# Will this change to a Trainium2 kernel pass its check?

The kernel runs 3 model parts in a row (gptneo, yuan, nllbd) on the 8 cores of one Trainium2 chip. It is written with Tile and Bass and kept as a source tree under src/, which a build step joins into one file. The check builds it, runs it in the instruction-level simulator with the race detector on, and compares the outputs with a reference. The source before the change passes.

## The change

~~~diff
--- a/src/schedule.py
+++ b/src/schedule.py
@@ -54,37 +54,40 @@
     values.close(core, 1)
     values.send(core)
     prepare.rows(core, 0)
-    warm.run(core, 3, "warm", core.mem["y_v1"][:, 0, :])
+    warm.run(core, 5, "warm", core.mem["y_v1"][:, 0, :])
     output.run(core, 0)
     norms.send(core, 0, core.mem["y1_own"][:, 0:128], core.mem["y1_own"][:, 0:128])
 def decode(core):
     mem = core.mem
     w = mem["n_w_qkv"].rearrange("p r n -> p (r n)")[:, 0:512]
     stream.issue(core, core.nc.scalar, nllbd.late(core, "a"), nllbd.W_O)
+    warm.run(core, 8, "n_rowp", w)
     norms.project(core, 0)
     total.clear(core)
     queries.run(core, 0)
     attend.run(core, 0)
     prepare.rows(core, 1)
     output.run(core, 1)
+    warm.run(core, 4, "n_pt0", w)
     residual.add(core, 0)
     norms.send(core, 1, mem["n_x"], mem["n_x_bf"])
     residual.keep(core, 0)
     stream.issue(core, core.nc.scalar, nllbd.late(core, "c"), nllbd.W_CO)
     sources.values(core)
+    warm.run(core, 4, "n_pt0", w)
     norms.project(core, 1)
     output.send(core)
     queries.run(core, 1)
     attend.run(core, 1)
     prepare.rows(core, 2)
-    warm.run(core, 1, "warm", w)
+    warm.run(core, 2, "warm", w)
     residual.add(core, 1)
     norms.send(core, 2, mem["n_x"], mem["n_x_bf"])
     residual.keep(core, 1)
     exchange.settle(core, "n_y1")
 def finish(core):
     w = core.mem["n_w_qkv"].rearrange("p r n -> p (r n)")[:, 0:512]
-    warm.run(core, 9, "warm", w)
+    warm.run(core, 8, "warm", w)
     norms.project(core, 2)
     ffn.run(core)
     warm.run(core, 9, "n_rowp", w)
~~~

## Review

The diff changes the arguments of warm.run and adds three calls with the tile names n_rowp and n_pt0. The question here is where warm.run is defined and which calls in src/ name it.

~~~text
$ grep -rnE 'warm\.run|def run\(core, (n|count)|n_pt0|n_rowp|"warm"' src
src/nllbd/prepare.py:16:    w, ps, cols = mem[("n_w_qkv", "n_w_cq", "n_w_up")[i]], mem["n_rowp"][:, : WIDTH[site]], slice(COL[site], COL[site] + WIDTH[site])
src/nllbd/attend.py:31:    act.copy(mem["n_pT"][:, 0, : BLOCKS[i], :], mem["n_pt0"][:, : BLOCKS[i], :]).then_inc(sem["n_pte"], 1)
src/schedule.py:33:    warm.run(core, 16, "y_sc0", mem["y_k0"][:, 0, :])
src/schedule.py:57:    warm.run(core, 3, "warm", core.mem["y_v1"][:, 0, :])
src/schedule.py:80:    warm.run(core, 1, "warm", w)
src/schedule.py:87:    warm.run(core, 9, "warm", w)
src/schedule.py:90:    warm.run(core, 9, "n_rowp", w)
src/common/warm.py:3:def run(core, n, bank, data):
src/common/arena.py:123:    "n_rowp": (6, (512,), F32),
src/common/arena.py:128:    "warm": (5, (512,), F32),
~~~

The grep gave src/common/warm.py line 3 as the definition, the old calls at src/schedule.py lines 33, 57, 80, 87 and 90, and the bank entries of n_rowp and warm at src/common/arena.py lines 123 and 128. The question here is what warm.run writes and on which engine.

~~~text
$ cat -n src/common/warm.py | sed -n '1,30p'
1	from src.common.arena import PSUM
2	from src.common.types import F32
3	def run(core, n, bank, data):
4	    pe, mem = core.nc.tensor, core.mem
5	    out = mem.in_bank(PSUM[bank][0], (512,), F32)
6	    for _ in range(n):
7	        pe.matmul(out, mem["ident"], data, start=True, stop=True)
~~~

The same grep pointed to src/common/arena.py lines 123 and 128 for the banks. The question here is which PSUM bank and shape each tile has, n_pt0 among them, and who shares a bank.

~~~text
$ cat -n src/common/arena.py | sed -n '85,150p'
85	    "vrow": (R8 + 38 * KB + 512, (128,), BF),
86	    "mask": (R8 + 38 * KB + 768, (128,), BF),
87	    "ident": (R8 + 39 * KB, (128,), BF),
88	    "ones": (R8 + 39 * KB + 256, (128,), BF),
89	    "cs": (R8 + 39 * KB + 512, (2, 64), BF),
90	    "vec": (R8 + 40 * KB, (96,), F32),
91	    "vec_bf": (R8 + 40 * KB + 384, (96,), BF),
92	    "small": (R8 + 40 * KB + 576, (40,), F32),
93	    "half": (R8 + 40 * KB + 736, (1,), F32),
94	    "gown": (R8 + 40 * KB + 768, (3,), F32),
95	}
96	SBUF = REGIONS | GPTNEO | YUAN | NLLBD | KEPT
97	PSUM = {
98	    "vec_p": (7, (96,), BF),
99	    "cs_p": (7, (128,), F32),
100	    **{f"t{i}": (i, (4, 128), BF) for i in range(4)},
101	    **{f"g_dn{i}": (i, (2, 256), F32) for i in range(4)},
102	    **{f"g_up{i}": (4 + i, (4, 128), F32) for i in range(2)},
103	    "g_y0": (6, (256,), F32),
104	    **{f"y_kt{i}": ((4, 5, 7)[i], (2, 512), BF) for i in range(3)},
105	    "y_qk": (6, (4, 2, 64), F32),
106	    "y_v": (0, (256,), F32),
107	    "y_tp": (1, (6, 128), BF),
108	    "y_sn": (1, (2, 128), F32),
109	    "y_pn": (1, (128,), F32),
110	    **{f"y_sc{i}": (2 + i, (4, 4, 32), F32) for i in range(2)},
111	    **{f"y_mx{i}": ((0, 6)[i], (128,), F32) for i in range(2)},
112	    **{f"y_y1{c}": ((2, 5)[c], (128,), F32) for c in range(2)},
113	    "n_u0": (0, (256,), F32),
114	    "n_u1": (4, (256,), F32),
115	    "n_mx": (0, (128,), F32),
116	    "n_payp": (1, (128,), BF),
117	    "n_qp": (1, (128,), BF),
118	    "n_kp": (5, (128,), BF),
119	    **{f"n_htp{c}": ((1, 5)[c], (2, 128), BF) for c in range(2)},
120	    **{f"n_sc{h}": (2 + h, (384,), F32) for h in range(2)},
121	    **{f"n_dn{h}": (2 + h, (512,), F32) for h in range(2)},
122	    **{f"n_pt{h}": (4 + h, (3, 128), BF) for h in range(2)},
123	    "n_rowp": (6, (512,), F32),
124	    **{f"n_memp{c}": ((4, 5, 7)[c], (8, 128), BF) for c in range(3)},
125	    "n_memk": (5, (384,), F32),
126	    "n_memv": (6, (3, 128), F32),
127	    "n_y": (7, (128,), F32),
128	    "warm": (5, (512,), F32),
129	}
~~~

The file src/common/warm.py lines 4-7 shows matmuls on nc.tensor with start=True over 512 F32 columns of a bank, with no semaphore wait in those lines; src/common/arena.py puts n_pt0, n_u1, g_up0 and n_memp0 in bank 4, n_rowp in bank 6, warm in bank 5. The question here is what stands around each changed call in src/schedule.py.

~~~text
$ cat -n src/schedule.py | sed -n '1,80p'
1	from src.common import consts, exchange, stream, vectors, warm
2	from src.gptneo import down, norm, reduce, up
3	from src.gptneo import plan as gptneo
4	from src.nllbd import attend, ffn, prepare, queries, residual, sources
5	from src.nllbd import norm as norms
6	from src.nllbd import plan as nllbd
7	from src.nllbd import reduce as total
8	from src.yuan import keys, output, project, rotary, scores, softmax, values
9	from src.yuan import plan as yuan
10	SEMS = consts.NAMES + stream.RING_NAMES + vectors.NAMES + gptneo.SEMS + yuan.SEMS + nllbd.SEMS
11	REMOTE = nllbd.REMOTE
12	SLOTS = exchange.SLOTS + gptneo.SLOTS + yuan.SLOTS + nllbd.SLOTS
13	def run(core):
14	    gptneo.load_input(core)
15	    vectors.load(core)
16	    mem, sync = core.mem, core.nc.sync
17	    stream.issue(core, sync, gptneo.stream(core), gptneo.UP)
18	    stream.issue(core, sync, yuan.stream(core, sync.partition_id(), nllbd.sources(core), nllbd.projections(core)), gptneo.END)
19	    consts.build(core)
20	    norm.run(core)
21	    pid = core.nc.gpsimd.partition_id()
22	    gptneo.own_input(core, pid)
23	    vectors.own_gains(core, pid)
24	    consts.build_late(core)
25	    up.run(core)
26	    vectors.spread_turns(core)
27	    down.run(core)
28	    reduce.send_parts(core)
29	    keys.transpose(core, range(0, 8))
30	    reduce.run(core)
31	    output.residual(core, pid)
32	    keys.transpose(core, range(8, 16))
33	    warm.run(core, 16, "y_sc0", mem["y_k0"][:, 0, :])
34	    project.run(core)
35	    rotary.turn(core)
36	    rotary.flip(core)
37	    prepare.columns(core)
38	    for n in range(16, 32):
39	        scores.cached(core, 0, [2 * n - 32, 2 * n - 31])
40	        keys.transpose(core, [n])
41	    scores.new(core)
42	    rotary.expand(core, 1)
43	    softmax.run(core, 0)
44	    scores.cached(core, 1, range(16))
45	    softmax.new_value(core, 0)
46	    sources.flip(core)
47	    scores.cached(core, 1, range(16, 32))
48	    sources.keys(core)
49	    values.run(core, 0, range(2))
50	    softmax.run(core, 1)
51	    values.close(core, 0)
52	    softmax.new_value(core, 1)
53	    values.run(core, 1, range(3))
54	    values.close(core, 1)
55	    values.send(core)
56	    prepare.rows(core, 0)
57	    warm.run(core, 3, "warm", core.mem["y_v1"][:, 0, :])
58	    output.run(core, 0)
59	    norms.send(core, 0, core.mem["y1_own"][:, 0:128], core.mem["y1_own"][:, 0:128])
60	def decode(core):
61	    mem = core.mem
62	    w = mem["n_w_qkv"].rearrange("p r n -> p (r n)")[:, 0:512]
63	    stream.issue(core, core.nc.scalar, nllbd.late(core, "a"), nllbd.W_O)
64	    norms.project(core, 0)
65	    total.clear(core)
66	    queries.run(core, 0)
67	    attend.run(core, 0)
68	    prepare.rows(core, 1)
69	    output.run(core, 1)
70	    residual.add(core, 0)
71	    norms.send(core, 1, mem["n_x"], mem["n_x_bf"])
72	    residual.keep(core, 0)
73	    stream.issue(core, core.nc.scalar, nllbd.late(core, "c"), nllbd.W_CO)
74	    sources.values(core)
75	    norms.project(core, 1)
76	    output.send(core)
77	    queries.run(core, 1)
78	    attend.run(core, 1)
79	    prepare.rows(core, 2)
80	    warm.run(core, 1, "warm", w)
~~~

The same arena lines leave open who still uses n_rowp and bank 4 when the new matmuls run; the first grep placed a user of n_rowp at src/nllbd/prepare.py line 16. The question here is which engines write and read it there and with which waits.

~~~text
$ cat -n src/nllbd/prepare.py | sed -n '1,50p'
1	from src.common.stream import RING, RING_NAMES
2	from src.common.vectors import ROWS, WIDTHS, first
3	from src.nllbd.config import BIAS, COL, SITES, WIDTH
4	from src.nllbd.plan import W_CQ, W_QKV, W_UP
5	def columns(core):
6	    pool, mem, sem = core.nc.gpsimd, core.mem, core.sem
7	    pool.wait_ge(sem["y_qkv"], 2)
8	    for s in SITES:
9	        for j, v in enumerate("gb"):
10	            at = first(ROWS, f"nllbd_{v}_{s}")
11	            vec = mem["vec_bf"][:, at : at + 8].unsqueeze(2).to_broadcast([128, 8, 64])
12	            pool.tensor_copy(mem[f"n_gb_{s}"][:, :, j, :], vec).then_inc(sem["n_gb"], 1)
13	def rows(core, i):
14	    pe, act, dve, mem, sem = core.nc.tensor, core.nc.scalar, core.nc.vector, core.mem, core.sem
15	    site = SITES[i]
16	    w, ps, cols = mem[("n_w_qkv", "n_w_cq", "n_w_up")[i]], mem["n_rowp"][:, : WIDTH[site]], slice(COL[site], COL[site] + WIDTH[site])
17	    for load in (range(W_QKV, W_QKV + 3), [W_CQ], [W_UP])[i]:
18	        pe.wait_ge(sem[RING_NAMES[load % RING]], 16 * (load // RING + 1))
19	    pe.wait_ge(sem["n_gb"], 6)
20	    pe.wait_ge(sem["y_mix"], 2)
21	    pe.wait_ge(sem["n_rowa"], i)
22	    pe.wait_ge(sem["n_rowv"], i)
23	    pe.wait_ge(sem["n_meme"], (4, 4, 5)[i])
24	    b = first(WIDTHS, BIAS[site])
25	    for r in range(8):
26	        if r == 7:
27	            pe.matmul(ps[64:128], mem["ones"][0:1, 0:64], mem["brow"][0:1, b : b + WIDTH[site]], start=False, stop=False)
28	        gb = mem[f"n_gb_{site}"][:, r].rearrange("p v c -> p (v c)")
29	        x = pe.matmul(ps, gb, w[:, r, :], start=r == 0, stop=r == 7)
30	    x.then_inc(sem["n_rows"], 1)
31	    for eng, half, j, done in ((act, ps[0:64], 0, "n_rowa"), (dve, ps[64:128], 1, "n_rowv")):
32	        eng.wait_ge(sem["n_rows"], i + 1)
33	        for to in (slice(0, 64), slice(64, 128)):
34	            out = mem["n_rows"][to, j, cols]
35	            x = act.copy(out, half) if eng is act else dve.tensor_copy(out, half)
36	        x.then_inc(sem[done], 1)
~~~

The arena lines put n_pt0 in bank 4, and the first grep placed a scalar-side copy of n_pt0 at src/nllbd/attend.py line 31. The question here is which instructions write and read n_pt0 and the score banks, and which semaphores order them.

~~~text
$ cat -n src/nllbd/attend.py | sed -n '1,70p'
1	from src.common.exchange import gather
2	from src.common.softmax import exponentials, shares
3	from src.common.types import FREE
4	from src.nllbd.config import BLOCKS
5	def run(core, i):
6	    nc, mem, sem = core.nc, core.mem, core.sem
7	    pe, act, dve, pool = nc.tensor, nc.scalar, nc.vector, nc.gpsimd
8	    n, kT, small = 128 * BLOCKS[i], mem[("n_kT", "n_ckT")[i]], mem["small"]
9	    value = (lambda c: mem["n_out"][:, 256:384]) if i == 0 else (lambda c: mem["n_cv"][:, c, :])
10	    pe.wait_ge(sem["n_flipe"], (2, 3)[i])
11	    if i == 1:
12	        pe.wait_ge(sem["n_meme"], 5)
13	    for h in range(2):
14	        hs = slice(64 * h, 64 * h + 64)
15	        pe.matmul(mem[f"n_sc{h}"][:, :n], mem["n_qT"][hs, :], kT[hs, :], start=i == 1, stop=True).then_inc(sem["n_sc"], 1)
16	    for h in range(2):
17	        dve.wait_ge(sem["n_sc"], 2 * i + h + 1)
18	        dve.reduce_max(small[:, 32 + h : 33 + h], mem[f"n_sc{h}"][:, :n], FREE, negate=True).then_inc(sem["n_max"], 1)
19	    for h in range(2):
20	        act.wait_ge(sem["n_max"], 2 * i + h + 1)
21	        exponentials(core, mem["n_p"][:, h, :n], mem[f"n_sc{h}"][:, :n], small[:, 32 + h : 33 + h], 1.0, small[:, 34 + h : 35 + h]).then_inc(sem["n_exp"], 1)
22	    for h in range(2):
23	        dve.wait_ge(sem["n_exp"], 2 * i + h + 1)
24	        part = (mem["n_pb"][:, h, :n], mem["n_p"][:, h, :n])
25	        shares(core, [part], small[:, 34 + h : 35 + h], small[:, 36 + h : 37 + h], "n_prob", 4 * i + 2 * h)
26	        pe.wait_ge(sem["n_prob"], 4 * i + 2 * h + 2)
27	        for c in range(BLOCKS[i]):
28	            x = pe.transpose(mem[f"n_pt{h}"][:, c, :], mem["n_pb"][:, h, 128 * c : 128 * c + 128], mem["ident"])
29	        x.then_inc(sem["n_pt"], 1)
30	    act.wait_ge(sem["n_pt"], 2 * i + 1)
31	    act.copy(mem["n_pT"][:, 0, : BLOCKS[i], :], mem["n_pt0"][:, : BLOCKS[i], :]).then_inc(sem["n_pte"], 1)
32	    dve.wait_ge(sem["n_pt"], 2 * i + 2)
33	    dve.tensor_copy(mem["n_pT"][:, 1, : BLOCKS[i], :], mem["n_pt1"][:, : BLOCKS[i], :]).then_inc(sem["n_ptv"], 1)
34	    pe.wait_ge(sem["n_post"], (4, 6)[i])
35	    for h in range(2):
36	        hs = slice(64 * h, 64 * h + 64)
37	        pe.wait_ge(sem[("n_pte", "n_ptv")[h]], i + 1)
38	        for c in range(BLOCKS[i]):
39	            x = pe.matmul(mem["n_mx"][hs, :], value(c)[:, hs], mem["n_pT"][:, h, c, :], start=c == 0, stop=c == BLOCKS[i] - 1)
40	    x.then_inc(sem["n_mix"], 1)
41	    act.wait_ge(sem["n_mix"], i + 1)
42	    if i == 1:
43	        act.wait_ge(sem["sent"], 96)
44	    act.copy(mem["n_mix_own"], mem["n_mx"]).then_inc(sem["n_mixe"], 1)
45	    pool.wait_ge(sem["n_mixe"], i + 1)
46	    gather(core, mem["n_mixes"], mem["n_mix_own"], ("n_mix_a", "n_mix_c")[i], "sent")
~~~

The file src/nllbd/prepare.py lines 29-36 shows matmuls into n_rowp, then act and dve reading its halves and raising n_rowa and n_rowv; src/nllbd/attend.py line 37 makes the PE wait for n_pte at i+1 after the copy of n_pt0. The new call on n_rowp comes after rows(0), output.run(0) and norms.send(0). The question here is whether output.run has a PE wait that follows both reads.

~~~text
$ cat -n src/yuan/output.py | sed -n '1,70p'
1	import concourse.bass as bass
2	from src.common import products
3	from src.common.exchange import ARRIVED, to_first
4	from src.common.stream import RING, RING_NAMES
5	from src.yuan.plan import W_O
6	def residual(core, pid):
7	    pool, mem, sem = core.nc.gpsimd, core.mem, core.sem
8	    pool.wait_ge(sem["g_y0_all"], ARRIVED)
9	    y0 = mem["y0"].rearrange("p r f -> p (r f)")
10	    for c in range(2):
11	        i = pool.tensor_copy(mem["y0_res"][:, c, :], y0[:, bass.ds(pid * 128 + 1024 * c, 128)])
12	    i.then_inc(sem["y_res"], 1)
13	def run(core, c):
14	    pe, dve, mem, sem = core.nc.tensor, core.nc.vector, core.mem, core.sem
15	    acc, mix, w = mem[f"y_y1{c}"], mem["y_mix"], mem[f"y_w_o{c}"]
16	    i = W_O[c]
17	    pe.wait_ge(sem[RING_NAMES[i % RING]], 16 * (i // RING + 1))
18	    pe.wait_ge(sem["y_soft"], 16)
19	    pe.wait_ge(sem["n_ptv"], c)
20	    pe.wait_ge(sem["y_res"], 1)
21	    products.add(core, acc, [mem["y0_res"][:, c, :]], start=True)
22	    pe.wait_ge(sem["y_mixes"], ARRIVED)
23	    products.chain(core, acc, [(mix[:, k // 2, k % 2, :], w[:, k, :]) for k in range(16)], start=False).then_inc(sem["y_out"], 1)
24	    dve.wait_ge(sem["y_out"], c + 1)
25	    dve.tensor_copy(mem["y1_own"][:, 128 * c : 128 * c + 128], acc).then_inc(sem["y_y1"], 1)
26	def send(core):
27	    core.nc.gpsimd.wait_ge(core.sem["y_y1"], 2)
28	    to_first(core, core.mem["y1"], core.mem["y1_own"], "n_y1")
~~~

The schedule lines show norms.send before the new n_rowp call and norms.project just after it and after the last n_pt0 call; arena lines put n_u1 in bank 4. The question here is which PE waits norm.py holds, and whether n_u1 or another tile of bank 4 is read there.

~~~text
$ cat -n src/nllbd/norm.py | sed -n '1,70p'
1	from src.common import products
2	from src.common.exchange import ARRIVED, gather
3	from src.common.norm import aggregate
4	from src.common.types import ACT, ALU, F32
5	from src.nllbd.config import BEFORE, COL, EPS, PIECES, POSTS, SITES, US, WIDTH
6	def send(core, i, x, x_bf):
7	    nc, mem, sem = core.nc, core.mem, core.sem
8	    pe, act, dve, pool = nc.tensor, nc.scalar, nc.vector, nc.gpsimd
9	    pay = mem["n_pay"]
10	    for eng in (pe, dve):
11	        eng.wait_ge(*((sem["y_y1"], 1) if i == 0 else (sem["n_xc"], 2 * i - (eng is pe))))
12	    for eng in (act, dve):
13	        eng.wait_ge(sem["sent"], 16 * BEFORE[i])
14	    pe.transpose(mem["n_payp"], x_bf, mem["ident"]).then_inc(sem["n_payt"], 1)
15	    act.wait_ge(sem["gown"], 1)
16	    act.wait_ge(sem["n_payt"], i + 1)
17	    act.activation(pay[:, 0:128], mem["n_payp"], ACT.Copy, scale=mem["gown"][:, i : i + 1]).then_inc(sem["n_paye"], 1)
18	    dve.bn_stats(pay.bitcast(F32)[:, 64:70], x).then_inc(sem["n_pay"], 1)
19	    pool.wait_ge(sem["n_paye"], i + 1)
20	    pool.wait_ge(sem["n_pay"], i + 1)
21	    if i == 1:
22	        pool.wait_ge(sem["n_clear"], 2)
23	    gather(core, mem["n_got"].bitcast(F32), pay.bitcast(F32), f"n_pay_{SITES[i]}", "sent")
24	def project(core, i):
25	    nc, mem, sem = core.nc, core.mem, core.sem
26	    pe, dve = nc.tensor, nc.vector
27	    site = SITES[i]
28	    got, small, u, z = mem["n_got"], mem["small"], (mem["n_u0"], mem["n_u1"]), mem["n_z"]
29	    w, rows = mem[("n_w_qkv", "n_w_cq", "n_w_up")[i]], mem["n_rows"][:, :, COL[site] : COL[site] + WIDTH[site]]
30	    dve.wait_ge(sem[f"n_pay_{site}"], ARRIVED)
31	    aggregate(core, got.bitcast(F32)[:, :, 64:70], small[:, 16:18], EPS, small[:, 18:20], "n_stat", 3 * i)
32	    pe.wait_ge(sem[f"n_pay_{site}"], ARRIVED)
33	    dve.wait_ge(sem["n_rowa"], i + 1)
34	    dve.wait_ge(sem["n_rowv"], i + 1)
35	    for j, (a, b) in enumerate(PIECES[i]):
36	        at = POSTS[i] + 2 * j
37	        products.chain(core, u[j][:, : b - a], [(got[:, r, 0:128], w[:, r, a:b]) for r in range(8)]).then_inc(sem["n_u"], 1)
38	        dve.wait_ge(sem["n_u"], US[i] + j + 1)
39	        dve.scalar_tensor_tensor(z[:, a:b], rows[:, 0, a:b], small[:, 16:17], u[j][:, : b - a], ALU.mult, ALU.subtract, reverse1=True).then_inc(sem["n_post"], 1)
40	        dve.wait_ge(sem["n_post"], at + 1)
41	        dve.wait_ge(sem["n_stat"], 3 * i + 3)
42	        dve.scalar_tensor_tensor(mem["n_out"][:, a:b], z[:, a:b], small[:, 19:20], rows[:, 1, a:b], ALU.mult, ALU.add).then_inc(sem["n_post"], 1)
~~~

The arena lines put n_u1, n_memk, n_memv and two of the three n_memp tiles in the banks at issue (4, 5 and 6), n_u0 in bank 0 and n_y in bank 7, and the schedule puts the two new n_pt0 calls before residual.add(0) and after sources.values. The question here is which lines in src/nllbd use these tiles, and which wait for or raise n_meme, n_rowa and n_rowv.

~~~text
$ grep -rnE 'n_u[01{]|n_memp|n_memk|n_memv|n_meme|n_memf|n_memt|n_rowa|n_rowv|n_htp|n_y"|"n_w_qkv"|def |pe\.wait_ge' src/nllbd
src/nllbd/norm.py:6:def send(core, i, x, x_bf):
src/nllbd/norm.py:24:def project(core, i):
src/nllbd/norm.py:28:    got, small, u, z = mem["n_got"], mem["small"], (mem["n_u0"], mem["n_u1"]), mem["n_z"]
src/nllbd/norm.py:29:    w, rows = mem[("n_w_qkv", "n_w_cq", "n_w_up")[i]], mem["n_rows"][:, :, COL[site] : COL[site] + WIDTH[site]]
src/nllbd/norm.py:32:    pe.wait_ge(sem[f"n_pay_{site}"], ARRIVED)
src/nllbd/norm.py:33:    dve.wait_ge(sem["n_rowa"], i + 1)
src/nllbd/norm.py:34:    dve.wait_ge(sem["n_rowv"], i + 1)
src/nllbd/queries.py:4:def run(core, i):
src/nllbd/queries.py:8:        pe.wait_ge(sem["mask"], 2)
src/nllbd/queries.py:11:    pe.wait_ge(sem["n_post"], (2, 6)[i])
src/nllbd/reduce.py:5:def run(core):
src/nllbd/reduce.py:8:    acc, at = mem["n_y"], first(WIDTHS, "nllbd_b_down")
src/nllbd/reduce.py:9:    pe.wait_ge(sem["n_xc"], 4)
src/nllbd/reduce.py:12:    pe.wait_ge(sem["n_x"], 2)
src/nllbd/reduce.py:14:    pe.wait_ge(sem["n_parts"], ARRIVED)
src/nllbd/reduce.py:22:def clear(core):
src/nllbd/sources.py:4:def flip(core):
src/nllbd/sources.py:6:    pe.wait_ge(sem[RING_NAMES[MEM % RING]], 16 * (MEM // RING + 1))
src/nllbd/sources.py:7:    pe.wait_ge(sem["y_kta"], 11)
src/nllbd/sources.py:8:    pe.wait_ge(sem["y_ktv"], 21)
src/nllbd/sources.py:12:            x = pe.transpose(mem[f"n_memp{c}"][:, r, :], mem["n_mem"][:, c, r::8], mem["ident"])
src/nllbd/sources.py:15:        act.copy(mem["n_memT"][:, :, c, :], mem[f"n_memp{c}"]).then_inc(sem["n_meme"], 1)
src/nllbd/sources.py:16:def keys(core):
src/nllbd/sources.py:18:    pe.wait_ge(sem[RING_NAMES[W_CK % RING]], 16 * (W_CK // RING + 1))
src/nllbd/sources.py:19:    pe.wait_ge(sem["n_meme"], 3)
src/nllbd/sources.py:21:        pe.matmul(mem["n_memk"], mem["n_w_ck"][:, r, :], mem["n_memT"][:, r].rearrange("p c t -> p (c t)"), start=r == 0, stop=False)
src/nllbd/sources.py:23:    pe.matmul(mem["n_memk"], mem["brow"][0:1, at : at + 128], mem["ones"][0:1, 0:1].to_broadcast([1, 384]), start=False, stop=True).then_inc(sem["n_mem"], 1)
src/nllbd/sources.py:25:    act.copy(mem["n_ckT"], mem["n_memk"]).then_inc(sem["n_meme"], 1)
src/nllbd/sources.py:26:def values(core):
src/nllbd/sources.py:28:    pe.wait_ge(sem[RING_NAMES[W_CV % RING]], 16 * (W_CV // RING + 1))
src/nllbd/sources.py:29:    pe.wait_ge(sem["n_meme"], 4)
src/nllbd/sources.py:30:    pe.wait_ge(sem["n_rowa"], 2)
src/nllbd/sources.py:31:    pe.wait_ge(sem["n_rowv"], 2)
src/nllbd/sources.py:35:            pe.matmul(mem["n_memv"][:, c, :], mem["n_memT"][:, r, c, :], mem["n_w_cv"][:, r, :], start=c == 0 and r == 0, stop=False, skip_group_check=True)
src/nllbd/sources.py:36:        x = pe.matmul(mem["n_memv"][:, c, :], mem["ones"][0:1, :], mem["brow"][0:1, at : at + 128], start=False, stop=True, skip_group_check=True)
src/nllbd/sources.py:39:    act.copy(mem["n_cv"], mem["n_memv"]).then_inc(sem["n_meme"], 1)
src/nllbd/plan.py:4:SEMS = ["n_gb", "n_rows", "n_rowa", "n_rowv", "n_mem", "n_meme", "n_pay", "n_payt", "n_paye", "n_payc", "n_stat", "n_u", "n_post"]
src/nllbd/plan.py:12:def rows(core, n):
src/nllbd/plan.py:14:def sources(core):
src/nllbd/plan.py:17:def projections(core):
(72 lines in all)
~~~

The src/yuan/output.py lines 17-22 and norm.py lines 10-14 show the PE waiting for a weight load, y_soft, n_ptv, y_res, y_mixes and y_y1, with y_y1 raised by dve; none of these names n_rowa. sources.values line 30-31 waits at 2. The question here is what stands between run and decode, and who else handles y_y1, y_mixes and n_rowa across src/.

~~~text
$ grep -rnE 'decode\(|schedule\.|in_bank|"n_rowa"|"n_rowv"|"y_y1"|"y_mixes"|"y_soft"|"y_res"|barrier|detect|tile_critical|critical' src
src/main.py:17:    core = Core(tc, ins, schedule.SEMS, schedule.REMOTE)
src/main.py:19:    with exchange.opened(core, schedule.SLOTS) as cc:
src/main.py:20:        core.open(cc, schedule.SLOTS)
src/main.py:21:        with tc.tile_critical(name="layers"):
src/main.py:22:            schedule.run(core)
src/main.py:23:        with tc.tile_critical(name="decode", sync_engine=EngineType.Pool):
src/main.py:24:            schedule.decode(core)
src/main.py:25:        with tc.tile_critical(name="finish", sync_engine=EngineType.Pool):
src/main.py:26:            schedule.finish(core)
src/main.py:27:        tc.no_sync_barrier()
src/nllbd/norm.py:11:        eng.wait_ge(*((sem["y_y1"], 1) if i == 0 else (sem["n_xc"], 2 * i - (eng is pe))))
src/nllbd/norm.py:33:    dve.wait_ge(sem["n_rowa"], i + 1)
src/nllbd/norm.py:34:    dve.wait_ge(sem["n_rowv"], i + 1)
src/nllbd/sources.py:30:    pe.wait_ge(sem["n_rowa"], 2)
src/nllbd/sources.py:31:    pe.wait_ge(sem["n_rowv"], 2)
src/nllbd/plan.py:4:SEMS = ["n_gb", "n_rows", "n_rowa", "n_rowv", "n_mem", "n_meme", "n_pay", "n_payt", "n_paye", "n_payc", "n_stat", "n_u", "n_post"]
src/nllbd/plan.py:20:    return loads + [(core.mem["n_w_cq"], rows(core, "cq"), [("y_mixes", ARRIVED)])]
src/nllbd/prepare.py:21:    pe.wait_ge(sem["n_rowa"], i)
src/nllbd/prepare.py:22:    pe.wait_ge(sem["n_rowv"], i)
src/nllbd/prepare.py:31:    for eng, half, j, done in ((act, ps[0:64], 0, "n_rowa"), (dve, ps[64:128], 1, "n_rowv")):
src/schedule.py:60:def decode(core):
src/common/warm.py:5:    out = mem.in_bank(PSUM[bank][0], (512,), F32)
src/common/memory.py:15:                self.placed[name] = self.in_bank(*PSUM[name])
src/common/memory.py:17:    def in_bank(self, bank, shape, dtype):
src/build.py:152:        return [x.decode() for x in lines]
src/yuan/output.py:12:    i.then_inc(sem["y_res"], 1)
src/yuan/output.py:18:    pe.wait_ge(sem["y_soft"], 16)
src/yuan/output.py:20:    pe.wait_ge(sem["y_res"], 1)
src/yuan/output.py:22:    pe.wait_ge(sem["y_mixes"], ARRIVED)
src/yuan/output.py:25:    dve.tensor_copy(mem["y1_own"][:, 128 * c : 128 * c + 128], acc).then_inc(sem["y_y1"], 1)
src/yuan/output.py:27:    core.nc.gpsimd.wait_ge(core.sem["y_y1"], 2)
src/yuan/values.py:9:        pe.wait_ge(sem["y_soft"], 8 * s + 8)
src/yuan/values.py:29:    gather(core, core.mem["y_mix"].rearrange("p r h b -> p r (h b)"), own, "y_mixes", "sent")
src/yuan/plan.py:4:SEMS += ["y_qx", "y_soft", "y_exp", "y_dg", "y_pv", "y_pn", "y_mx", "y_mix", "y_out", "y_y1", "y_res"]
src/yuan/plan.py:5:SLOTS = ["y_mixes"]
src/yuan/softmax.py:8:    at, soft = 8 * s, sem["y_soft"]
src/yuan/softmax.py:23:    shares(core, [(pb, p[:, 0:128]), (small[:, 8:9], p[:, 128:129])], small[:, 6:7], small[:, 7:8], "y_soft", at + 3)
src/yuan/softmax.py:34:    dve.wait_ge(sem["y_soft"], 8 * s + 8)
~~~

The PE wait for n_rowa at 1 (prepare.py line 21, in rows(1)) comes after the new call, and the listed lines show none between rows(0) and that call, so the act read of n_rowp rests on the boundary: src/main.py lines 21-24 put run and decode in two tile_critical sections, decode with Pool as sync_engine. The question here is which library lines define tile_critical and sync_engine, and how a section's entry and exit order the engines.

~~~text
$ grep -rnE 'sync_engine|def tile_critical|def .*critical' lib/concourse
(library or docs, not printed)
~~~

The library search showed the tile_critical stub at lines 849-851 of lib/concourse/tile_rust.pyi, with sync_engine optional, and a boundary-insertion stub at line 1127, but no rule of ordering. The question here is what the docs pages say about how entry to a critical section orders the engines with the section before.

~~~text
$ grep -rnE 'sync_engine|tile_critical|critical section|no_sync_barrier' docs
(library or docs, not printed)
~~~

The docs hits bear on the boundary question: docs/trainium-docs/programming-models/02-tile.md line 522 counts the entry of a critical section without done= among the places that serialize, and src/main.py lines 23 and 25 pass no done=. The entry code itself was not read. Does the changed kernel pass with eight matmuls on bank 6 after that entry?

## Verdict

1. The change adds discarded PE matmuls in banks 6 and 4 and alters counts in bank 5. warm.py 3-7 has no wait or increment, so no semaphore count moves.
2. Bank 6, the heaviest risk: prepare.rows(0) lets act and dve read n_rowp (prepare.py 31-36). The PE formerly waited for n_rowa and n_rowv at 1 in rows(1) (21-22); the new call precedes that. The dve read precedes y_y1, awaited by the PE (output.py 25, norm.py 11). No PE wait that was read, standing between rows(0) and the new call, covers the act read. The new call stands in section decode (main.py 23), behind only a stream.issue on nc.scalar; the section's entry without done= serializes, by 02-tile.md line 522. This likely orders the read first.
3. Bank 4, n_pt0: the PE waits for n_pte at attend.py 37 before both new calls. n_u1 is covered by n_post at 4 (attend.py 34), n_memp0 by n_meme at 4 (prepare.py 23). The next n_u1 write is on the PE too.
4. Bank 5: at line 80 n_pt1 is covered by n_ptv (attend.py 37) and n_memk by n_meme (prepare.py 23). The counts at lines 57, 80 and 87 change at existing places.
5. Open: the late loads of nllbd/plan.py were not read, so an overwrite of n_w_qkv beside the two bank 4 calls is not excluded. The old code still reads w at lines 80, 87 and 90, which makes it unlikely.
6. Outcome: likely passes.

Forecast: passes.

## The check

~~~text
tile_stack_gptneo_yuan_nllbd.py: 40 modules, 1171 lines
Relative error of output 0 in the simulator: 2.730e-03
Relative error of output 1 in the simulator: 3.998e-03
Relative error of output 2 in the simulator: 6.328e-03
1 passed
~~~

## What the pass rests on

The check printed a pass, and it does not show why; for the act read of n_rowp, no PE wait that was read stands between rows(0) and the new call to cover it. The grep placed the three sections at src/main.py lines 21-26. The question here is whether anything else stands between schedule.run and schedule.decode.

~~~text
$ cat -n src/main.py | sed -n '1,35p'
1	from concourse.mybir import EngineType
2	from src import schedule
3	from src.common import exchange
4	from src.common.core import Core
5	ALL = ("core_a", "core_b", "hbm")
6	def input_shard_spec():
7	    cols, rows, vec = (None, ALL), (ALL, None), (ALL,)
8	    spec = {"gptneo_w_up": cols, "gptneo_b_up": vec, "gptneo_b_down": vec, "gptneo_w_down": rows}
9	    spec |= {f"yuan_w_{n}": cols for n in "qkv"}
10	    spec |= {f"yuan_{n}_past": (None, ALL, None, None) for n in "kv"}
11	    for n in ("q", "k", "v", "o", "cq", "ck", "cv", "co", "up", "down"):
12	        spec[f"nllbd_w_{n}"] = rows if n == "down" else cols
13	        spec[f"nllbd_b_{n}"] = vec
14	    return spec
15	def tile_stack_gptneo_yuan_nllbd_kernel(tc, ins, outs):
16	    nc = tc.nc
17	    core = Core(tc, ins, schedule.SEMS, schedule.REMOTE)
18	    mem = core.mem
19	    with exchange.opened(core, schedule.SLOTS) as cc:
20	        core.open(cc, schedule.SLOTS)
21	        with tc.tile_critical(name="layers"):
22	            schedule.run(core)
23	        with tc.tile_critical(name="decode", sync_engine=EngineType.Pool):
24	            schedule.decode(core)
25	        with tc.tile_critical(name="finish", sync_engine=EngineType.Pool):
26	            schedule.finish(core)
27	        tc.no_sync_barrier()
28	    nc.sync.dma_start(outs[0][:, :], mem["y0"].rearrange("p r f -> p (r f)"))
29	    for c in range(2):
30	        half = outs[1][:, 1024 * c : 1024 * c + 1024].rearrange("p (r f) -> p r f", r=8)
31	        nc.sync.dma_start(half, mem["y1"][:, :, 128 * c : 128 * c + 128])
32	    nc.scalar.dma_start(outs[2][:, :], mem["y2"].rearrange("p r f -> p (r f)"))
~~~

The output.py lines 21-23 build the PE work through products.add and products.chain, whose bodies are not yet printed. The question here is whether these helpers hold a PE wait that could order the act read of n_rowp before a later matmul.

~~~text
$ cat -n src/common/products.py | sed -n '1,40p'
1	def chain(core, acc, pairs, start=True, stop=True):
2	    n = len(pairs)
3	    for i, (a, b) in enumerate(pairs):
4	        x = core.nc.tensor.matmul(acc, a, b, start=start and i == 0, stop=stop and i == n - 1)
5	    return x
6	def row(core, acc, bias, stop=False):
7	    return core.nc.tensor.matmul(acc, core.mem["ones"][0:1, :], bias, start=True, stop=stop)
8	def add(core, acc, terms, start=False, stop=False):
9	    return chain(core, acc, [(core.mem["ident"], t) for t in terms], start, stop)
~~~

The docs line 522 named the entry of a section as a serializing point, and lines 118-135 of the same page, docs/trainium-docs/programming-models/02-tile.md, treat sections without done=. The question here is what that page says the entry waits for and which engines it covers.

~~~text
$ cat -n docs/trainium-docs/programming-models/02-tile.md | sed -n '114,180p'
(library or docs, not printed)
~~~

src/main.py lines 21-24 show only the section boundary between the schedule calls, products.py holds no wait, and page 02-tile.md says of a section without done= that, by default, entering it holds back every engine used in its body until four or more kinds of work that Tile scheduled before it in the context are done, among them any instruction on which a later one waits, and that these engines are drained at the exit; GpSimd is the exception if tc.wait_critical_data_deps() is called in the body, since its wait then moves to that call. The page warns of waits that end too soon when the engine given as sync_engine= is absent from the body and is not SP; Pool is in the body of decode (attend.py 45). Does the race detector object once the same eight matmuls stand just before that boundary?

The boundary at src/main.py lines 21-24 should make the PE wait until act has finished its copies of n_rowp rows 0 to 63 (prepare.py 31-36). The patch moves the eight matmuls from decode to the end of schedule.run, with the same data and bank. There no PE wait that was read follows n_rowa at 1: y_y1, raised by dve at output.py 25 and awaited by the PE at norm.py 11, covers the dve copies but not those of act. The write of bank 6 should be reported as a data race with that read.

~~~diff
--- a/src/schedule.py
+++ b/src/schedule.py
@@ -57,11 +57,11 @@
     warm.run(core, 5, "warm", core.mem["y_v1"][:, 0, :])
     output.run(core, 0)
     norms.send(core, 0, core.mem["y1_own"][:, 0:128], core.mem["y1_own"][:, 0:128])
+    warm.run(core, 8, "n_rowp", core.mem["n_w_qkv"].rearrange("p r n -> p (r n)")[:, 0:512])
 def decode(core):
     mem = core.mem
     w = mem["n_w_qkv"].rearrange("p r n -> p (r n)")[:, 0:512]
     stream.issue(core, core.nc.scalar, nllbd.late(core, "a"), nllbd.W_O)
-    warm.run(core, 8, "n_rowp", w)
     norms.project(core, 0)
     total.clear(core)
     queries.run(core, 0)
~~~

The conflict is likely between a PE matmul from src/common/warm.py line 7 and the act copy of n_rowp at src/nllbd/prepare.py line 35.

~~~text
tile_stack_gptneo_yuan_nllbd.py: 40 modules, 1171 lines
E   concourse.bass_interp.WorkerRaceCondition: Worker process crashed during simulation: 1 (exit code 1), 2 (exit code 1), 3 (exit code 1), 4 (exit code 1), 5 (exit code 1), 7 (exit code 1), 8 (exit code 1)
E   Worker 1 raised bass_rust.PsumBankConflict: PSUM bank conflict (core 0): PE WRITE(bank6) and the earlier Activation READ(bank6) both use PSUM bank 6, partitions 0-31, and nothing orders them: the earlier instruction is Activation instruction #66 and engine PE is only synchronized with Activation instructions through #64. Two engines may not access one 2048-byte PSUM bank within the same 32-partition quadrant at the same time, reads included and whether or not their bytes overlap (here partitions 0-63 on Activation and 0-127 on PE): the bank is one single-ported RAM per partition and the hardware does not arbitrate. On trn2 the NEFF runs to completion and NRT reports TRAINIUM_NC_ERROR_TYPE_PSUM_COLLISION (NRT_EXEC_COMPLETED_WITH_ERR, code 1004), a colliding read can return corrupted data and a colliding Activation or DVE write is mostly dropped; measured for every pairing of a PE write, an Activation read or write and a DVE read or write in one block, clean across quadrants and across banks. Order the two with a semaphore wait, or put them on different banks. (neuron-cc's schedule
E   Prior Instruction I-1561 : ACT TensorCopy out=[dt.float32@timed_kernel/n_rows_1559_set+131072:[[2048, 64], [1, 384]]] in=[dt.float32@bank6_set:[[512, 64], [1, 384]]]  update:S[n_rowa]++1 layer=timed_kernel
E   Current Instruction I-1608 :  PE Matmult out=[dt.float32@bank6_set:[[512, 128], [1, 512]]] in=[dt.bfloat16@timed_kernel/n_w_qkv_149_set:[[3072, 128], [1, 512]], dt.bfloat16@timed_kernel/ident_209_set:[[128, 128], [1, 128]]] start_tensor_calc=True stop_tensor_calc=True tile_size=(128, 128) tile_position=(0, 0)  layer=timed_kernel
E   Prior READ AP: PhysicalAccessPattern(ap=[[512, 64], [1, 384]], offset=0, dtype=dt.float32, dynamic_ap_info=None, memref='bank6', memsetref='bank6_set', shape_register=None, bass_ap=None)
E   Current WRITE AP: PhysicalAccessPattern(ap=[[512, 128], [1, 512]], offset=0, dtype=dt.float32, dynamic_ap_info=None, memref='bank6', memsetref='bank6_set', shape_register=None, bass_ap=None)
E   Prior Instruction Traceback:
E     File "test_sim_stack_gptneo_yuan_nllbd.py", line 1161, in test_tile_stack_gptneo_yuan_nllbd
E       _rtest()
E     File "test_sim_stack_gptneo_yuan_nllbd.py", line 867, in test_tile_stack_gptneo_yuan_nllbd
E       _ret = tile_stack_gptneo_yuan_nllbd_kernel(tc, ins, outs)
E     File "src/main.py:22, in tile_stack_gptneo_yuan_nllbd_kernel
E       schedule__run(core)
E     File "src/schedule.py:56, in schedule__run
E       nllbd_prepare__rows(core, 0)
E     File "src/nllbd/prepare.py:35, in nllbd_prepare__rows
E       x = act.copy(out, half) if eng is act else dve.tensor_copy(out, half)
E   Current Instruction Traceback:
E     File "test_sim_stack_gptneo_yuan_nllbd.py", line 1161, in test_tile_stack_gptneo_yuan_nllbd
E       _rtest()
E     File "test_sim_stack_gptneo_yuan_nllbd.py", line 867, in test_tile_stack_gptneo_yuan_nllbd
E       _ret = tile_stack_gptneo_yuan_nllbd_kernel(tc, ins, outs)
E     File "src/main.py:22, in tile_stack_gptneo_yuan_nllbd_kernel
E       schedule__run(core)
E     File "src/schedule.py:60, in schedule__run
E       common_warm__run(core, 8, "n_rowp", core.mem["n_w_qkv"].rearrange("p r n -> p (r n)")[:, 0:512])
E     File "src/common/warm.py:7, in common_warm__run
E       pe.matmul(out, mem["ident"], data, start=True, stop=True)
E   (The other workers' errors are in this exception's `raised`, and on stderr.)
1 failed
~~~

## Why

In src/nllbd/prepare.py, rows(0) has act and dve copy n_rowp out of bank 6. The eight added PE matmuls of src/common/warm.py overwrite that bank before the PE's wait for n_rowa at 1 in rows(1). In the version that passed they stand in section decode of src/main.py, behind its boundary with section layers. Moved to the end of schedule.run, with the same bank and data, they failed: worker 1 reported the PE write against act's copy, with nothing ordering the two. This bears out that the boundary orders them, without isolating decode's entry from the exit of layers.

Here a PE write to bank 6 after act's rows(0) copy held with the layers-decode boundary between them, and failed with neither that boundary nor a PE wait for n_rowa at 1 between them.

Read before the verdict: src/common/warm.py:1-30, src/common/arena.py:85-150, src/schedule.py:1-80, src/nllbd/prepare.py:1-50, src/nllbd/attend.py:1-70, src/yuan/output.py:1-70, src/nllbd/norm.py:1-70.
